# Will this change to a Trainium2 kernel pass its check?

The kernel runs 3 model parts in a row (pe, gru, lumina) on the 8 cores of one Trainium2 chip. It is written with Tile and Bass and kept as a source tree under src/, which a build step joins into one file. The check builds it, runs it in the instruction-level simulator with the race detector on, and compares the outputs with a reference. The source before the change passes.

## The change

~~~diff
--- a/src/common/norm.py
+++ b/src/common/norm.py
@@ -41,4 +41,21 @@
     k.act.after(k.dve, m)
     marks = [(line, affine(k, line, out[:, i], c[:, i], gain(i), bias(i))) for i, line in ((i, (k.dve, k.act)[i % 2]) for i in range(chunks))]
     return marks[-2:]
+def short_norm(k, x_mark, x, xb, c, sq, ln, rstd, chunks, n, width, eps, banks, out, gain, bias, idle):
+    nc, sb = k.nc, k.sb
+    wide = lambda column: column.unsqueeze(2).broadcast_to([P, chunks, n])
+    row = lambda ap: ap.unsqueeze(1).broadcast_to([P, chunks, n])
+    total = sums(k, [(xb[:, i], k.dve, x_mark - 1) for i in range(chunks)], banks[0], n)
+    idle(0)
+    k.dve.after(k.pe, total)
+    centred = k.dve.chain(nc.vector.scalar_tensor_tensor(out=c, in0=row(sb.bank(banks[0])[:, 0:n]), scalar=-1.0 / width, in1=x, op0=ALU.mult, op1=ALU.add))
+    k.act.after(k.dve, centred)
+    squared = k.act.mark(nc.scalar.activation(out=sq, in_=c, func=ACT.Square))
+    total = sums(k, [(sq[:, i], k.act, squared) for i in range(chunks)], banks[1], n)
+    idle(1)
+    m = root(k, banks[1], n, total, width, eps, ln, rstd)
+    k.dve.chain(nc.vector.tensor_mul(c, c, wide(gain)))
+    k.dve.after(k.act, m)
+    k.dve.chain(nc.vector.tensor_mul(c, c, row(rstd)))
+    return k.dve.mark(nc.vector.tensor_add(out, c, wide(bias)))
 
--- a/src/lumina/output.py
+++ b/src/lumina/output.py
@@ -30,16 +30,13 @@
     twice = sb.l_xT[:, :, :].rearrange("p c t -> p (c t)").unsqueeze(1).broadcast_to([P, 2, XC * OWN])
     x2 = sb.l_x2[:, :, :].rearrange("p (two c) t -> p two (c t)", two=2)
     k.dve.after(k.act, x_mark)
+    k.dve.mark(nc.vector.tensor_tensor(out=sb.l_x2b[:, :, :].rearrange("p (two c) t -> p two (c t)", two=2), in0=x2, in1=twice, op=ALU.add))
     x2_mark = k.dve.mark(nc.vector.tensor_tensor(out=x2, in0=x2, in1=twice, op=ALU.add))
-    k.act.after(k.dve, x2_mark)
-    copied = k.act.mark(nc.scalar.copy(sb.l_x2b[:, :, :], sb.l_x2[:, :, :]))
-    h2 = norm.feature_norm(
-        k, sb.l_x2[:, :, :], x2_mark, [(sb.l_x2b[:, i], k.act, copied) for i in range(KC)], sb.l_c[:, :, :], sb.l_sq2[:, :, :], sb.l_rstd[:, 1], sb.l_rstd[:, 0],
-        KC, OWN, WIDTH, sb.k_eps[:, 1:2], BANKS_NORM, sb.l_h2[:, :, :], lambda i: sb.l_g2[:, i : i + 1], lambda i: mod.vector(k, SHIFT_M, i),
-        lambda i: warm(k, BANK_SPARE, (4, 6)[i]),
+    h2 = norm.short_norm(
+        k, x2_mark, sb.l_x2[:, :, :], sb.l_x2b[:, :, :], sb.l_c[:, :, :], sb.l_sq2[:, :, :], sb.l_rstd[:, 1], sb.l_rstd[:, 0], KC, OWN, WIDTH,
+        sb.k_eps[:, 1:2], BANKS_NORM, sb.l_h2[:, :, :], sb.l_g2[:, :], mod.vector(k, SHIFT_M, 0, KC), lambda i: warm(k, BANK_SPARE, (3, 5)[i]),
     )
-    for line, mark in h2:
-        k.pool.after(line, mark)
+    k.pool.after(k.dve, h2)
     k.x.gather("h2", sb.l_h2all[:, :, :, :].rearrange("p r c t -> p r (c t)"), sb.l_h2[:, :, :].rearrange("p c t -> p (c t)"), (k.pool, "att"))
     warm(k, BANK_SPARE, 16)
     return x2_mark
--- a/src/schedule.py
+++ b/src/schedule.py
@@ -19,6 +19,7 @@
         g, late, early = gru.run(k, entry)
         x = enter.norm_and_send(k, g, late)
         wide, narrow = mlp.rows(k, y)
+        k.x.arrived(k.pool, "nall")
         y0.send(k, 0, 128, sb.pe_y0n[:, 0], (k.act, wide))
         y0.send(k, 128, 32, sb.pe_y0n[0:32, 1], (k.dve, narrow))
         y1.send(k, 64, 32, sb.g_y1[0:32, 1], (k.act, late))
@@ -33,6 +34,7 @@
     with passage(k, "middle", plan.MIDDLE_USE):
         x2 = lumina.middle(k, x)
         sent = k.x.sent
+        k.x.arrived(k.sp, "h2")
     y0.store(k, k.outs[0], 10, 0)
     with passage(k, "tail", plan.TAIL_USE, (y2,)):
         rows = mlp_of_lumina.run(k, x2, sent)
~~~

## Review

The change replaces feature_norm by short_norm in src/lumina/output.py and adds two k.x.arrived lines in src/schedule.py. This read asks in which order src/schedule.py issues the passes around the two new arrived lines.

~~~text
$ cat -n src/schedule.py | sed -n '1,60p'
1	from concourse import mybir
2	from src.common.results import Rows
3	from src.common.sections import passage, trunk
4	from src.gru import layer as gru
5	from src.lumina import enter, plan
6	from src.lumina import layer as lumina
7	from src.lumina import mlp as mlp_of_lumina
8	from src.pe import layer as pe
9	from src.pe import mlp
10	def run(k):
11	    with k.tc.manual_schedule(engines={mybir.EngineType.SP}):
12	        stages(k)
13	def stages(k):
14	    sb = k.sb
15	    y0, y1, y2 = Rows(k, "y0", 160, 1024), Rows(k, "y1", 96, 768), Rows(k, "y2", 32, 1536)
16	    with trunk(k, "trunk"):
17	        y, entry = pe.run(k)
18	        angles = lumina.Angles(k)
19	        g, late, early = gru.run(k, entry)
20	        x = enter.norm_and_send(k, g, late)
21	        wide, narrow = mlp.rows(k, y)
22	        y0.send(k, 0, 128, sb.pe_y0n[:, 0], (k.act, wide))
23	        y0.send(k, 128, 32, sb.pe_y0n[0:32, 1], (k.dve, narrow))
24	        y1.send(k, 64, 32, sb.g_y1[0:32, 1], (k.act, late))
25	        y1.send(k, 0, 64, sb.g_y1[0:64, 0], (k.act, early()))
26	        angles.make(k)
27	    with passage(k, "heads", plan.HEADS_USE, (y0, y1)):
28	        lumina.prefetch_late(k)
29	        lumina.heads(k, angles.mark)
30	        y1.arrived(k, k.sp)
31	        y0.arrived(k, k.sp)
32	    y1.store(k, k.outs[1], 6, 0)
33	    with passage(k, "middle", plan.MIDDLE_USE):
34	        x2 = lumina.middle(k, x)
35	        sent = k.x.sent
36	    y0.store(k, k.outs[0], 10, 0)
37	    with passage(k, "tail", plan.TAIL_USE, (y2,)):
38	        rows = mlp_of_lumina.run(k, x2, sent)
39	        y2.send(k, 0, 32, sb.l_yn[:, :], *rows)
40	        k.x.departed(k.pool, k.x.sent)
41	        y2.arrived(k, k.sp)
42	    y2.store(k, k.outs[2], 2, 0)
~~~

src/schedule.py lines 16 to 42 show trunk, heads, middle and tail in order; the arrived lines go after line 21 and after line 35. This grep asks where arrived, departed, gather and sent are defined and used in src/.

~~~text
$ grep -rnE 'arrived|departed|\.gather\(|\.sent\b|nall|\.x = ' src
src/main.py:18:        self.stream, self.x = Stream(tc, self.sp), Exchange(tc, nc)
src/pe/output.py:28:        k.x.arrived(k.pe, f"mix{j}")
src/pe/layer.py:15:        self.x = [Batch(tc, f"x{t}") for t in range(TILES)]
src/pe/layer.py:44:    k.x.arrived(k.sp, "mix2")
src/pe/layer.py:62:        k.x.departed(line, k.x.sent)
src/schedule.py:30:        y1.arrived(k, k.sp)
src/schedule.py:31:        y0.arrived(k, k.sp)
src/schedule.py:35:        sent = k.x.sent
src/schedule.py:40:        k.x.departed(k.pool, k.x.sent)
src/schedule.py:41:        y2.arrived(k, k.sp)
src/common/results.py:14:    def arrived(self, k, line):
src/common/results.py:16:            k.x.arrived(line, key)
src/common/exchange.py:4:        self.left, self.sent = tc.alloc_semaphore("exchange_left"), 0
src/common/exchange.py:8:            self.arrived(*behind)
src/common/exchange.py:11:        self.sent += self.nc.gpsimd.remote_dma_broadcast_local_sem_inc
src/common/exchange.py:13:        return self.sent
src/common/exchange.py:18:    def arrived(self, line, key):
src/common/exchange.py:23:    def departed(self, line, sent):
src/lumina/reduce.py:6:    k.x.departed(line, free)
src/lumina/reduce.py:14:    k.x.arrived(k.pe, key)
src/lumina/output.py:22:    reduce.exchange(k, "att", spreads, "nall")
src/lumina/output.py:43:    k.x.gather("h2", sb.l_h2all[:, :, :, :].rearrange("p r c t -> p r (c t)"), sb.l_h2[:, :, :].rearrange("p c t -> p (c t)"), (k.pool, "att"))
src/lumina/layer.py:9:    k.x.arrived(k.sp, "nall")
src/lumina/mlp.py:8:    k.x.arrived(k.pe, "h2")
src/lumina/plan.py:25:    ("l_nall", L0 + 7680, (P, 8, 6, 32), BF, "up", "l_in"),
src/lumina/plan.py:62:    "k_mats", "k_eps", "k_minus", "v_cols", "l_mod", "l_g1", "l_g2", "l_nall", "l_hT", "l_cosT", "l_sinT",
src/lumina/mod.py:37:    k.x.gather("mod", sb.l_mod[:, :, :], sb.l_modown[:, :])
src/lumina/mod.py:41:    k.x.arrived(k.dve, "mod")
src/lumina/enter.py:34:    k.x.gather("nall", sb.l_nall[:, :, :, :].rearrange("p r c t -> p r (c t)"), sb.l_nT[:, :, :].rearrange("p c t -> p (c t)"), (k.pool, "mod"))
src/lumina/enter.py:57:        k.x.arrived(line, "nall")
src/lumina/enter.py:61:        marks.append((line, norm.affine(k, line, dst, sb.l_nall[:, :, c % XC], sb.l_g1[:, c : c + 1], mod.vector(k, SHIFT_A, c))))
~~~

That grep showed arrived in src/common/exchange.py at line 18 and gathers of mod, nall and h2. This read asks what arrived does per call: whether it consumes a count, and what a gather waits on and increments.

~~~text
$ cat -n src/common/exchange.py | sed -n '1,40p'
1	class Exchange:
2	    def __init__(self, tc, nc):
3	        self.tc, self.nc = tc, nc
4	        self.left, self.sent = tc.alloc_semaphore("exchange_left"), 0
5	        self.came = {}
6	    def send(self, key, dst, src, behind=None, **pattern):
7	        if behind:
8	            self.arrived(*behind)
9	        sem = self.tc.alloc_semaphore(f"came_{key}")
10	        self.nc.gpsimd.remote_dma_broadcast_einops(dst, src, sem, self.left, **pattern)
11	        self.sent += self.nc.gpsimd.remote_dma_broadcast_local_sem_inc
12	        self.came[key] = (sem, 16)
13	        return self.sent
14	    def gather(self, key, dst, src, behind=None):
15	        return self.send(key, dst, src, behind, repeat="R p f -> S p R f")
16	    def scatter(self, key, dst, src, behind=None):
17	        return self.send(key, dst, src, behind, rearrange="R p S f -> S p R f")
18	    def arrived(self, line, key):
19	        sem, value = self.came[key]
20	        if line.seen.get(key, 0) < value:
21	            line.e.wait_ge(sem, value)
22	            line.seen[key] = value
23	    def departed(self, line, sent):
24	        if line.seen.get("left", 0) < sent:
25	            line.e.wait_ge(self.left, sent)
26	            line.seen["left"] = sent
~~~

exchange.py lines 18 to 22 wait without consuming the count. The diff adds short_norm to src/common/norm.py after feature_norm. This read asks what sums, root, affine and feature_norm do, and which waits each of them issues.

~~~text
$ cat -n src/common/norm.py | sed -n '1,60p'
1	from src.common.names import ACT, ALU, P
2	def affine(k, line, out, x, scale, shift):
3	    if line is k.act:
4	        return line.mark(k.nc.scalar.activation(out=out, in_=x, func=ACT.Identity, scale=scale, bias=shift))
5	    return line.mark(k.nc.vector.tensor_scalar(out=out, in0=x, scalar1=scale, scalar2=shift, op0=ALU.mult, op1=ALU.add))
6	def sums(k, parts, bank, n):
7	    ps = k.sb.bank(bank)[:, 0:n]
8	    for i, (part, line, mark) in enumerate(parts):
9	        k.pe.after(line, mark)
10	        inst = k.nc.tensor.matmul(ps, lhsT=k.sb.k_ones[:, :], rhs=part, start=(i == 0), stop=(i == len(parts) - 1))
11	    return k.pe.mark(inst)
12	def root(k, bank, n, mark, width, eps, ln, rstd):
13	    nc = k.nc
14	    k.act.after(k.pe, mark)
15	    m = k.act.mark(nc.scalar.activation(out=ln, in_=k.sb.bank(bank)[:, 0:n], func=ACT.Ln, scale=1.0 / width, bias=eps))
16	    k.act.after(k.act, m)
17	    m = k.act.mark(nc.scalar.activation(out=rstd, in_=ln, func=ACT.Exp, scale=-0.5))
18	    return m
19	def feature_norm(k, x, x_mark, parts, c, sq, ln, rstd, chunks, n, width, eps, banks, out, gain, bias, idle=None):
20	    nc, sb = k.nc, k.sb
21	    total = sums(k, parts, banks[0], n)
22	    mean = sb.bank(banks[0])[:, 0:n].unsqueeze(1).broadcast_to([P, chunks, n])
23	    k.dve.after(k.pe, total)
24	    k.dve.after(k.dve, x_mark)
25	    centred = k.dve.mark(nc.vector.scalar_tensor_tensor(out=c, in0=mean, scalar=-1.0 / width, in1=x, op0=ALU.mult, op1=ALU.add))
26	    if idle:
27	        idle(0)
28	    k.act.after(k.dve, centred)
29	    half = chunks // 2
30	    squares = []
31	    for a, b in ((0, half), (half, chunks)):
32	        m = k.act.mark(nc.scalar.activation(out=sq[:, a:b], in_=c[:, a:b], func=ACT.Square))
33	        squares += [(sq[:, i], k.act, m) for i in range(a, b)]
34	    total = sums(k, squares, banks[1], n)
35	    if idle:
36	        idle(1)
37	    m = root(k, banks[1], n, total, width, eps, ln, rstd)
38	    k.dve.after(k.act, m)
39	    k.dve.after(k.dve, centred)
40	    m = k.dve.chain(nc.vector.tensor_mul(c, c, rstd.unsqueeze(1).broadcast_to([P, chunks, n])))
41	    k.act.after(k.dve, m)
42	    marks = [(line, affine(k, line, out[:, i], c[:, i], gain(i), bias(i))) for i, line in ((i, (k.dve, k.act)[i % 2]) for i in range(chunks))]
43	    return marks[-2:]
~~~

norm.py shows feature_norm waits for root before it overwrites c, while short_norm multiplies c by gain before that wait. This grep asks where mark, chain and after are defined.

~~~text
$ grep -rnE 'def (mark|chain|after|warm|bank|vector|passage|trunk)|class (Line|Stream|Kernel)' src
src/common/warm.py:1:def warm(k, bank, count):
src/common/arena.py:31:    def bank(self, first, count=1):
src/common/arena.py:33:    def bank_bf(self, first, count=1):
src/common/sections.py:2:def trunk(k, name):
src/common/sections.py:5:def passage(k, name, uses, rows=()):
src/common/lines.py:1:class Line:
src/common/lines.py:7:    def mark(self, inst):
src/common/lines.py:11:    def chain(self, inst):
src/common/lines.py:15:    def after(self, line, value):
src/common/stream.py:2:class Stream:
src/lumina/mod.py:5:def vector(k, which, c=0, count=1):
~~~

The definitions of mark, chain and after lie in src/common/lines.py. This read asks what each does with the engine's semaphore, and whether mark alone leaves the next instruction on the same engine unordered.

~~~text
$ cat -n src/common/lines.py | sed -n '1,40p'
1	class Line:
2	    def __init__(self, tc, engine, name):
3	        self.e, self.name = engine, name
4	        self.sem = tc.alloc_semaphore(f"line_{name}")
5	        self.n = 0
6	        self.seen = {}
7	    def mark(self, inst):
8	        inst.then_inc(self.sem, 1)
9	        self.n += 1
10	        return self.n
11	    def chain(self, inst):
12	        value = self.mark(inst)
13	        self.after(self, value)
14	        return value
15	    def after(self, line, value):
16	        if value and self.seen.get(line.name, 0) < value:
17	            self.e.wait_ge(line.sem, value)
18	            self.seen[line.name] = value
19	class Batch:
20	    def __init__(self, tc, name):
21	        self.name, self.sem, self.n = name, tc.alloc_semaphore(f"batch_{name}"), 0
22	    def load(self, engine, out, in_):
23	        engine.dma_start(out=out, in_=in_).then_inc(self.sem, 16)
24	        self.n += 16
25	        return self
26	    def done(self, line):
27	        if line.seen.get(self.name, 0) < self.n:
28	            line.e.wait_ge(self.sem, self.n)
29	            line.seen[self.name] = self.n
~~~

lines.py shows mark only increments; after waits, chain calls after, and Batch.done waits for a batch. In the diff, short_norm gives its multiply by gain no wait on ACT's Square, and its centring none on x2_mark. This read asks what passage and trunk add, such as Tile dependencies.

~~~text
$ cat -n src/common/sections.py | sed -n '1,50p'
1	from contextlib import contextmanager
2	def trunk(k, name):
3	    return k.tc.tile_critical(name=name)
4	@contextmanager
5	def passage(k, name, uses, rows=()):
6	    fin = k.tc.alloc_semaphore(f"fin_{name}")
7	    lines = (k.pe, k.act, k.dve, k.pool, k.sp)
8	    done = {(fin, len(lines)): k.sb.whole(uses)}
9	    done |= {(r.got, 1): [r.buf[:, :, :]] for r in rows}
10	    with k.tc.tile_critical(name=name, done=done):
11	        yield
12	        for line in lines:
13	            line.after(line, line.n)
14	            line.e.nop().then_inc(fin, 1)
~~~

sections.py shows each passage is a tile_critical block with done=; at lines 12 to 14 each of the five lines calls after with its own count n, which waits for its last mark if it has one, and then increments fin. This grep asks what docs/ says about tile_critical and about ordering inside it.

~~~text
$ grep -rnE 'tile_critical|same engine|same-engine|race detector|in[- ]order' docs
(library or docs, not printed)
~~~

The grep pointed to docs/trainium-docs/programming-models/02-tile.md line 118, which says that a critical body is raw Bass: from one instruction in it to the next Tile puts in no wait, even on one engine. This read asks whether warm, at src/common/warm.py line 1, makes DVE wait for ACT.

~~~text
$ cat -n src/common/warm.py | sed -n '1,20p'
1	def warm(k, bank, count):
2	    rhs = k.sb.k_mats[:, :, :].rearrange("p a b -> p (a b)")
3	    for _ in range(count):
4	        k.nc.tensor.matmul(k.sb.bank(bank), lhsT=k.sb.k_ident[:, :], rhs=rhs, start=True, stop=True)
~~~

warm.py issues PE matmuls only, so no DVE wait comes from it. This read turns to src/lumina/mod.py, whose vector function starts at line 5 and whose result is an argument of short_norm. It asks whether vector issues any wait on DVE and what shape it returns, and how the mod gather is sent.

~~~text
$ cat -n src/lumina/mod.py | sed -n '1,50p'
1	from src.common import vectors
2	from src.common.names import ACT, P
3	from src.lumina.config import GAIN_A, GAIN_M, KC
4	BANK = 7
5	def vector(k, which, c=0, count=1):
6	    at = KC * which + c
7	    return k.sb.l_mod[:, :, :].rearrange("p r j -> p (r j)")[:, at : at + count]
8	def condition(k, cols):
9	    nc, sb = k.nc, k.sb
10	    cond = vectors.col(k, "lumina_cond", 0, KC)
11	    k.act.after(*cols)
12	    k.pool.after(*cols)
13	    k.pool.after(k.act, k.act.mark(nc.scalar.activation(out=sb.l_th[:, :], in_=cond, func=ACT.Tanh, scale=0.5)))
14	    k.pool.chain(nc.gpsimd.tensor_mul(sb.l_c0[:, :], sb.l_th[:, :], cond))
15	    k.pool.chain(nc.gpsimd.tensor_add(sb.l_c0[:, :], sb.l_c0[:, :], cond))
16	    return k.pool.mark(nc.gpsimd.tensor_scalar_mul(sb.l_silu[:, :], sb.l_c0[:, :], 0.5))
17	def chunk(k, j, silu):
18	    nc, sb = k.nc, k.sb
19	    w, key, at = {5: (sb.l_w_mod2, "l_mod2", 0), 6: (sb.l_w_mod1, "l_mod0", 0), 7: (sb.l_w_mod1, "l_mod0", 1), 8: (sb.l_w_mod3, "l_mod3", 0)}.get(
20	        j, (sb.l_w_mod0, "l_mod1", j)
21	    )
22	    k.pe.after(k.pool, silu)
23	    k.stream.wait(k.pe, key)
24	    for c in range(KC):
25	        inst = nc.tensor.matmul(sb.bank(BANK)[:, j : j + 1], lhsT=w[:, c, at * P : (at + 1) * P], rhs=sb.l_silu[:, c : c + 1], start=(c == 0), stop=(c == KC - 1))
26	    return inst
27	def columns(k, silu, blocks):
28	    for j in blocks:
29	        inst = chunk(k, j, silu)
30	    return k.pe.mark(inst)
31	def send(k, mark, past):
32	    for line, m in past:
33	        k.pool.after(line, m)
34	    nc, sb = k.nc, k.sb
35	    k.dve.after(k.pe, mark)
36	    k.pool.after(k.dve, read := k.dve.mark(nc.vector.tensor_add(sb.l_modown[:, :], sb.bank(BANK)[:, 0:9], vectors.col(k, "lumina_b_mod", 0, 9))))
37	    k.x.gather("mod", sb.l_mod[:, :, :], sb.l_modown[:, :])
38	    return read
39	def gains(k):
40	    nc, sb = k.nc, k.sb
41	    k.x.arrived(k.dve, "mod")
42	    nc.vector.tensor_scalar_add(sb.l_g1[:, :], vector(k, GAIN_A, 0, KC), 1.0)
43	    return k.dve.mark(nc.vector.tensor_scalar_add(sb.l_g2[:, :], vector(k, GAIN_M, 0, KC), 1.0))
~~~

mod.py line 5 vector returns a view, so no DVE wait comes from it. The open hazard on the trunk side is the Pool wait on nall, placed ahead of the y0 and y1 sends. The first grep put the nall gather at src/lumina/enter.py line 34 and readers' waits at line 57. This read asks what the gather waits for on Pool, and whether any core's nall send depends on a later Pool instruction.

~~~text
$ cat -n src/lumina/enter.py | sed -n '1,65p'
1	from src.common import consts, norm, rope
2	from src.common.lines import Batch
3	from src.common.names import ALU, P
4	from src.lumina import load, mod
5	from src.lumina.config import EPS, KC, SHIFT_A, XC
6	BANK_X, BANK_N, BANK_ANGLES = 5, 6, 7
7	def turn(k, rows, mark, bank, out, copier):
8	    ps = k.sb.bank_bf(bank)[:, 0 : XC * 32]
9	    k.pe.after(*mark)
10	    for c in range(XC):
11	        inst = k.nc.tensor.transpose(ps[:, c * 32 : (c + 1) * 32], rows[:, c * P : (c + 1) * P], k.sb.k_ident[0:32, 0:32])
12	    copier.after(k.pe, k.pe.mark(inst))
13	    copy = k.nc.scalar.copy if copier is k.act else k.nc.vector.tensor_copy
14	    return copier.mark(copy(out.rearrange("p c t -> p (c t)"), ps))
15	def norm_and_send(k, g, rows_mark):
16	    nc, sb = k.nc, k.sb
17	    y = sb.g_y1[0:32, 1]
18	    k.dve.after(k.act, rows_mark)
19	    for i in range(2):
20	        inst = nc.vector.bn_stats(sb.v_st[0:32, 0, i], y[:, 384 * i : 384 * i + 384])
21	    k.dve.chain(inst)
22	    stats = k.dve.mark(nc.vector.bn_aggr(sb.v_mv[0:32, 0], sb.v_st[0:32, 0].rearrange("p a b -> p (a b)")))
23	    rs = sb.v_rs[0:32, 0:1]
24	    k.pool.after(k.dve, stats)
25	    k.pool.chain(nc.gpsimd.tensor_scalar_add(rs, sb.v_mv[0:32, 0, 1:2], EPS))
26	    root = k.pool.mark(consts.inverse_root(k, rs, 1, 32))
27	    k.dve.after(k.pool, root)
28	    k.dve.after(k.dve, stats)
29	    n = k.dve.mark(nc.vector.tensor_scalar(out=sb.l_n[0:32, :], in0=y, scalar1=sb.v_mv[0:32, 0, 0:1], scalar2=rs, op0=ALU.subtract, op1=ALU.mult))
30	    k.pe.after(k.act, g.heads[6])
31	    k.pe.after(k.dve, g.tails[6])
32	    x = turn(k, y, (k.act, rows_mark), BANK_X, sb.l_xT[:, :, :], k.act)
33	    k.pool.after(k.dve, turn(k, sb.l_n[0:32, :], (k.dve, n), BANK_N, sb.l_nT[:, :, :], k.dve))
34	    k.x.gather("nall", sb.l_nall[:, :, :, :].rearrange("p r c t -> p r (c t)"), sb.l_nT[:, :, :].rearrange("p c t -> p (c t)"), (k.pool, "mod"))
35	    return x
36	def load_angles(k):
37	    batch = Batch(k.tc, "l_angles")
38	    k.pool.after(k.pe, k.down_done)
39	    load.angles(k, batch)
40	    return batch
41	def tables(k, batch):
42	    sb = k.sb
43	    batch.done(k.pool)
44	    angles = rope.Tables(sb.l_angx, BANK_ANGLES)
45	    angles.add(k, [(sb.l_angn[:, i], out[:, :].rearrange("p (c s b) -> p s c b", s=2, b=16)) for i, out in enumerate((sb.l_cosT, sb.l_sinT))])
46	    return angles.copied
47	def blank(k):
48	    nc, sb = k.nc, k.sb
49	    nc.vector.memset(sb.l_qa[64:128, :, :], 0.0)
50	    nc.vector.memset(sb.l_ka[64:128, :, :], 1.0)
51	    return k.dve.mark(nc.vector.memset(sb.l_va[:, :, :, :], 1.0))
52	def spread(k, gains):
53	    sb, marks = k.sb, []
54	    k.act.after(k.dve, gains)
55	    k.dve.after(k.dve, gains)
56	    for line in (k.dve, k.act):
57	        k.x.arrived(line, "nall")
58	    for c in range(KC):
59	        dst = sb.l_hT[:, c].rearrange("p (r t) -> p r t", t=32)
60	        line = (k.dve, k.act)[c % 2]
61	        marks.append((line, norm.affine(k, line, dst, sb.l_nall[:, :, c % XC], sb.l_g1[:, c : c + 1], mod.vector(k, SHIFT_A, c))))
62	    return marks
~~~

enter.py line 34 sends nall before the new Pool wait. What remains open to the run: does DVE's multiply by gain collide with ACT's Square on l_c, and DVE's centring with the unwaited x2 add?

## Verdict

1. The change replaces feature_norm by short_norm, multiplies l_c by gain before the rstd wait, and adds waits on nall (Pool) and h2 (SP).
2. Weightiest: overwrite of l_c. Before, norm.py lines 38 to 40 made DVE wait for root's last mark; root waits for PE's sums, which wait for ACT's Square. Now tensor_mul(c, c, wide(gain)) precedes k.dve.after(k.act, m). After centred, DVE has waited for itself alone; ACT's Square starts on the same mark. warm.py issues PE matmuls, mod.py line 5 returns a view, and lines.py lines 7 to 18 add no other wait. 02-tile.md line 118: critical bodies are raw. ACT reads and DVE writes l_c unordered: fires.
3. Centring reads l_x2. Before, norm.py line 24 waited for x_mark. Now DVE knows PE's total, which covers x_mark - 1, the l_x2b write, but not the later add into l_x2. This read-after-write on DVE lacks a wait; likely reported too.
4. Pool's nall wait: enter.py line 34 issues the gather earlier, and exchange.py lines 18 to 22 consume no count. Closed.

Forecast: data race.

## The check

~~~text
tile_stack_pe_gru_lumina.py: 44 modules, 1728 lines
E   concourse.bass_interp.WorkerRaceCondition: Worker process crashed during simulation: 1 (exit code 1), 2 (exit code 1), 3 (exit code 1), 4 (exit code 1), 5 (exit code 1), 6 (exit code 1), 7 (exit code 1), 8 (exit code 1)
E   Worker 1 raised bass_rust.RaceCondition: Single-core race (core 0)
E   READ(timed_kernel/l_x2_214) without proper synchronization with prior op WRITE(timed_kernel/l_x2_214) which is DVE instruction #278, but this READ is only synchronized with DVE instructions through #277.
E   Prior Instruction I-3901 : DVE TensorTensor out=[dt.float32@timed_kernel/l_x2_214_set:[[384, 128], [1, 384]]] in=[dt.float32@timed_kernel/l_x2_214_set:[[384, 128], [1, 384]], dt.bfloat16@timed_kernel/l_xT_191_set:[[192, 128], [0, 2], [1, 192]]] op=AluOpType.add  update:S[line_dve]++1 layer=timed_kernel
E   Current Instruction I-3919 : DVE TensorScalarPtr wait:S[line_pe]>=335 out=[dt.float32@timed_kernel/l_c_216_set:[[384, 128], [1, 384]]] in=[dt.float32@psum_banks_set+1536:[[4096, 128], [0, 12], [1, 32]], -0.0006510416666666666, dt.float32@timed_kernel/l_x2_214_set:[[384, 128], [1, 384]]] op0=AluOpType.mult reverse0=False op1=AluOpType.add reverse1=False apply_transpose=False is_tensor_scalar_addr=False is_scalar_tensor_tensor=True is_tensor_tensor_scan=False negate_second_output=False  update:S[line_dve]++1 layer=timed_kernel
E   Prior WRITE AP: PhysicalAccessPattern(ap=[[384, 128], [1, 384]], offset=0, dtype=dt.float32, dynamic_ap_info=None, memref='timed_kernel/l_x2_214', memsetref='timed_kernel/l_x2_214_set', shape_register=None, bass_ap=None)
E   Current READ AP: PhysicalAccessPattern(ap=[[384, 128], [1, 384]], offset=0, dtype=dt.float32, dynamic_ap_info=None, memref='timed_kernel/l_x2_214', memsetref='timed_kernel/l_x2_214_set', shape_register=None, bass_ap=None)
E   Shadow view of prior WRITE:2266
E   Shadow view of current READ:2266
E   Prior Instruction Traceback:
E     File "test_sim_stack_pe_gru_lumina.py", line 1161, in test_tile_stack_pe_gru_lumina
E       _rtest()
E     File "test_sim_stack_pe_gru_lumina.py", line 867, in test_tile_stack_pe_gru_lumina
E       _ret = tile_stack_pe_gru_lumina_kernel(tc, ins, outs)
E     File "src/main.py:35, in tile_stack_pe_gru_lumina_kernel
E       schedule__run(k)
E     File "src/schedule.py:12, in schedule__run
E       schedule__stages(k)
E     File "src/schedule.py:35, in schedule__stages
E       x2 = lumina_layer__middle(k, x)
E     File "src/lumina/layer.py:24, in lumina_layer__middle
E       x2 = lumina_output__finish(k, x)
E     File "src/lumina/output.py:34, in lumina_output__finish
E       x2_mark = k.dve.mark(nc.vector.tensor_tensor(out=x2, in0=x2, in1=twice, op=common_names__ALU.add))
E   Current Instruction Traceback:
E     File "test_sim_stack_pe_gru_lumina.py", line 1161, in test_tile_stack_pe_gru_lumina
E       _rtest()
E     File "test_sim_stack_pe_gru_lumina.py", line 867, in test_tile_stack_pe_gru_lumina
E       _ret = tile_stack_pe_gru_lumina_kernel(tc, ins, outs)
E     File "src/main.py:35, in tile_stack_pe_gru_lumina_kernel
E       schedule__run(k)
E     File "src/schedule.py:12, in schedule__run
E       schedule__stages(k)
E     File "src/schedule.py:35, in schedule__stages
E       x2 = lumina_layer__middle(k, x)
E     File "src/lumina/layer.py:24, in lumina_layer__middle
E       x2 = lumina_output__finish(k, x)
E     File "src/lumina/output.py:35, in lumina_output__finish
E       h2 = common_norm__short_norm(
E     File "src/common/norm.py:51, in common_norm__short_norm
E       centred = k.dve.chain(nc.vector.scalar_tensor_tensor(out=c, in0=row(sb.bank(banks[0])[:, 0:n]), scalar=-1.0 / width, in1=x, op0=common_names__ALU.mult, op1=common_names__ALU.add))
E   caused by RuntimeError: in instruction I-3919: OpDebugInfo(OpDebugInfoData { op_name: None, tensorizer_id: None, filename: Some("tile_stack_pe_gru_lumina.py"), lineno: Some(477), bass_funcname: Some("common_norm__short_norm"), kernel_name: Some("test_tile_stack_pe_gru_lumina:timed_kernel"), 
E   (The other workers' errors are in this exception's `raised`, and on stderr.)
1 failed
~~~

## Finding the cause

The run stopped on DVE's read of l_x2 in instruction I-3919, which knew DVE only through #277 while the writer is #278. This read asks at which lines of the changed norm.py the centring, Square and gain multiply stand, and which waits precede them.

~~~text
$ cat -n src/common/norm.py | sed -n '40,62p'
40	    m = k.dve.chain(nc.vector.tensor_mul(c, c, rstd.unsqueeze(1).broadcast_to([P, chunks, n])))
41	    k.act.after(k.dve, m)
42	    marks = [(line, affine(k, line, out[:, i], c[:, i], gain(i), bias(i))) for i, line in ((i, (k.dve, k.act)[i % 2]) for i in range(chunks))]
43	    return marks[-2:]
44	def short_norm(k, x_mark, x, xb, c, sq, ln, rstd, chunks, n, width, eps, banks, out, gain, bias, idle):
45	    nc, sb = k.nc, k.sb
46	    wide = lambda column: column.unsqueeze(2).broadcast_to([P, chunks, n])
47	    row = lambda ap: ap.unsqueeze(1).broadcast_to([P, chunks, n])
48	    total = sums(k, [(xb[:, i], k.dve, x_mark - 1) for i in range(chunks)], banks[0], n)
49	    idle(0)
50	    k.dve.after(k.pe, total)
51	    centred = k.dve.chain(nc.vector.scalar_tensor_tensor(out=c, in0=row(sb.bank(banks[0])[:, 0:n]), scalar=-1.0 / width, in1=x, op0=ALU.mult, op1=ALU.add))
52	    k.act.after(k.dve, centred)
53	    squared = k.act.mark(nc.scalar.activation(out=sq, in_=c, func=ACT.Square))
54	    total = sums(k, [(sq[:, i], k.act, squared) for i in range(chunks)], banks[1], n)
55	    idle(1)
56	    m = root(k, banks[1], n, total, width, eps, ln, rstd)
57	    k.dve.chain(nc.vector.tensor_mul(c, c, wide(gain)))
58	    k.dve.after(k.act, m)
59	    k.dve.chain(nc.vector.tensor_mul(c, c, row(rstd)))
60	    return k.dve.mark(nc.vector.tensor_add(out, c, wide(bias)))
~~~

norm.py line 51 reads l_x2 after line 50's wait on PE, and lines 44 to 50 hold no DVE wait for x_mark; line 57 overwrites l_c with no wait for line 53. Do the two missing waits, once added, let the check pass?

The message names DVE's read of l_x2 by I-3919 (norm.py line 51) against DVE's write by I-3901 (output.py line 34). That write is #278, x_mark; the reader knows DVE through #277, x_mark - 1, which marks the l_x2b write. Line 48 makes PE wait for x_mark - 1, and line 50 passes just that on. In output.py, mark does not wait on the engine itself. feature_norm waits for x_mark at line 24; short_norm dropped that wait. The same function has a second gap, not named by the message: line 57 overwrites l_c while ACT's Square at line 53 may still read it, since DVE waits for ACT only at line 58. Waiting for squared keeps the gain multiply ahead of the rstd wait.

~~~diff
--- a/src/common/norm.py
+++ b/src/common/norm.py
@@ -48,12 +48,14 @@
     total = sums(k, [(xb[:, i], k.dve, x_mark - 1) for i in range(chunks)], banks[0], n)
     idle(0)
     k.dve.after(k.pe, total)
+    k.dve.after(k.dve, x_mark)
     centred = k.dve.chain(nc.vector.scalar_tensor_tensor(out=c, in0=row(sb.bank(banks[0])[:, 0:n]), scalar=-1.0 / width, in1=x, op0=ALU.mult, op1=ALU.add))
     k.act.after(k.dve, centred)
     squared = k.act.mark(nc.scalar.activation(out=sq, in_=c, func=ACT.Square))
     total = sums(k, [(sq[:, i], k.act, squared) for i in range(chunks)], banks[1], n)
     idle(1)
     m = root(k, banks[1], n, total, width, eps, ln, rstd)
+    k.dve.after(k.act, squared)
     k.dve.chain(nc.vector.tensor_mul(c, c, wide(gain)))
     k.dve.after(k.act, m)
     k.dve.chain(nc.vector.tensor_mul(c, c, row(rstd)))
~~~

The check likely passes: the centring waits for the add into l_x2, and the gain multiply waits for ACT's Square. The multiply by gain before rstd changes rounding only, and neither added wait closes a cycle, since both marks are issued earlier.

~~~text
tile_stack_pe_gru_lumina.py: 44 modules, 1730 lines
Relative error of output 0 in the simulator: 2.944e-03
Relative error of output 1 in the simulator: 3.911e-03
Relative error of output 2 in the simulator: 4.379e-03
1 passed
~~~

The fix was run again with one part left out at a time (lines of the changed kernel):
- src/common/norm.py:51: needed; without it: E   concourse.bass_interp.WorkerRaceCondition: Worker process crashed during simulation: 1 (exit code 1), 2 (exit code 1), 3 (exit code 1), 4 (exit code 1), 5 (exit code 1), 6 (exit code 1), 7 (exit c
- src/common/norm.py:57: needed; without it: E   concourse.bass_interp.WorkerRaceCondition: Worker process crashed during simulation: 1 (exit code 1), 2 (exit code 1), 4 (exit code 1), 5 (exit code 1), 6 (exit code 1), 7 (exit code 1), 8 (exit c

## Why

In src/common/norm.py as first changed, short_norm lacked two waits on DVE. Line 51 reads l_x2; through PE's sums DVE had waited for x_mark - 1, the l_x2b write, while the add into l_x2 carries x_mark, and the first run's RaceCondition names this read and this add. Line 57 overwrites l_c without a wait for ACT's Square at line 53, which reads it. With both waits added the check passed; leaving out either one brought back a WorkerRaceCondition, but neither printed excerpt names a tile, so that the second race is on l_c rests on the code. In the source before and in the version that passed, DVE waited for x_mark before centring and for an ACT mark at or after the last Square before overwriting l_c; with either wait missing, the run raced.

Read before the verdict: src/schedule.py:1-60, src/common/exchange.py:1-40, src/common/norm.py:1-60, src/common/lines.py:1-40, src/common/sections.py:1-50, src/common/warm.py:1-20, src/lumina/mod.py:1-50, src/lumina/enter.py:1-65.
